# Will this change to a Trainium2 kernel pass its check?

The kernel runs 4 model parts in a row (moonenc, mixerb, ret350, qwenmoe) on the 8 cores of one Trainium2 chip. It is written with Tile and Bass and kept as a source tree under src/, which a build step joins into one file. The check builds it, runs it in the instruction-level simulator with the race detector on, and compares the outputs with a reference. The source before the change passes.

## The change

~~~diff
--- a/src/common/arena.py
+++ b/src/common/arena.py
@@ -5,7 +5,7 @@
 SMALL_MOONENC, SMALL_MIXERB, SMALL_RET350, SMALL_QWENMOE = 4608, 7168, 13824, 14336
 HAND = 19456
 WORK = 26752
-SPARE = WORK + 27 * 1024
+SPARE = WORK + 24192
 LAND = 60416
 LAND_MIXERB = LAND + 18944
 TABLES_RET350 = LAND + 22016
--- a/src/common/consts.py
+++ b/src/common/consts.py
@@ -9,11 +9,12 @@
         ("mv", [128, 8], F32),
     ]
 def build(nc, c):
+    nc.gpsimd.memset(c["minus_half"], -0.5)
     nc.gpsimd.memset(c["ones"], 1.0)
-    nc.gpsimd.memset(c["minus_half"], -0.5)
     nc.gpsimd.affine_select(
         c["ident"], c["ones"], pattern=[[-1, 128]], compare_op=ALU.is_equal, fill=0.0, base=0, channel_multiplier=1
     )
+def build_late(nc, c):
     nc.gpsimd.memset(c["pick"], 1.0)
     nc.gpsimd.affine_select(
         c["pick"], c["pick"], pattern=[[-1, 24], [0, 80]], compare_op=ALU.is_equal, fill=0.0, base=0, channel_multiplier=1
--- /dev/null
+++ b/src/common/warm.py
@@ -0,0 +1,8 @@
+def run(k, count, pair, half=1):
+    moving = k.c["ones"].unsqueeze(1).to_broadcast([128, 4, 128])
+    out = k.arena.bank(pair, half).rearrange("p (a b) -> p a b", a=4)
+    with k.tc.tile_critical(name="warm", done={(k.warm, 1): [k.c["ones"], k.arena.pairs[pair][:]]}):
+        for i in range(count):
+            mm = k.nc.tensor.matmul(out, k.c["ones"], moving, start=True, stop=True)
+        mm.then_inc(k.warm, 1)
+
--- a/src/mixerb/load.py
+++ b/src/mixerb/load.py
@@ -1,4 +1,4 @@
-from src.mixerb.config import OWN, TB, WIDTH
+from src.mixerb.config import OWN, WIDTH
 from src.moonenc.config import SEGMENTS
 def small(k, t):
     nc, ins = k.nc, k.ins
@@ -19,13 +19,14 @@
     for at, n, first in SEGMENTS:
         rows = ins["mixerb_w_tu0"][first : first + 8 * n, :].rearrange("(r t) f -> t r f", t=n)
         out.append((t["w_tu0"], t["w_tu0"][at : at + n], rows))
-    for at, n, first in SEGMENTS:
-        for b in range(TB):
-            cols = ins["mixerb_w_td0"][b * 128 : b * 128 + 128, first : first + 8 * n].rearrange("p (r t) -> p r t", t=n)
-            out.append((t["w_td0"], t["w_td0"][:, b, :, at : at + n], cols))
+    out.append((t["td_raw"], t["td_raw"], ins["mixerb_w_td0"].rearrange("(b p) n -> p b n", p=128)))
     out.append((t["w_c0up"], t["w_c0up"], ins["mixerb_w_c0up"].rearrange("(b p) n -> p b n", p=128)))
     return out
 def down(k, t):
     src = k.ins["mixerb_w_c0down"].rearrange("(b p) n -> p b n", p=128)
     return [(t["w_c0down"], t["w_c0down"][:, 6 * i : 6 * i + 6], src[:, 6 * i : 6 * i + 6]) for i in range(4)]
+def owner_order(k, t):
+    for at, n, first in SEGMENTS:
+        src = t["td_raw"][:, :, first : first + 8 * n].rearrange("p b (r t) -> p b r t", t=n)
+        k.nc.gpsimd.tensor_copy(t["w_td0"][:, :, :, at : at + n], src)
 
--- a/src/mixerb/plan.py
+++ b/src/mixerb/plan.py
@@ -35,6 +35,7 @@
     t = a.pack(arena.SMALL_MIXERB, arena.SMALL_RET350, SMALL)
     t |= a.pack(arena.HAND + 1664, arena.WORK, [("xm", [OWN, WIDTH], BF16), ("y1", [OWN, 1024], BF16)])
     t |= a.pack(arena.SLOT_C, arena.SLAB, WEIGHTS)
+    t |= a.pack(arena.SPARE + 5632, arena.LAND, [("td_raw", [128, TB, 8 * OWN], BF16)])
     t |= a.pack(arena.SLOT_A, arena.SLOT_B, [("w_c0down", [128, FB, WIDTH], BF16)])
     t |= a.pack(arena.WORK, arena.LAND, WORK)
     t |= a.pack(arena.LAND_MIXERB, arena.TABLES_RET350, LAND)
--- a/src/mixerb/run.py
+++ b/src/mixerb/run.py
@@ -3,6 +3,7 @@
 def prepare(k, t):
     k.nc.gpsimd.tensor_copy(t["gb32"][:, 0, :], t["g_c0"])
     k.nc.gpsimd.tensor_copy(t["gb32"][:, 1, :], t["b_c0"])
+    load.owner_order(k, t)
 def mix(k, t):
     rows.run(k, k.ticks[0], t)
     exchange.scatter(k, "rows", t["h_all"], t["hm"], "R p (S c) -> S p R c")
--- a/src/moonenc/load.py
+++ b/src/moonenc/load.py
@@ -1,9 +1,9 @@
 from concourse import bass
 from src.common.types import ALU
 from src.moonenc.config import HEAD, KB, SEGMENTS
-def tokens(k, engine, dst, name):
+def tokens(k, engine, pid, dst, name):
     for at, rows, first in SEGMENTS:
-        engine.dma_start(out=dst[at : at + rows, :], in_=k.ins[name][bass.ds(first + k.pid * rows, rows), :])
+        engine.dma_start(out=dst[at : at + rows, :], in_=k.ins[name][bass.ds(first + pid * rows, rows), :])
 def weights(k, w, i):
     out = []
     for n in ("w_k", "w_v", "w_q", "w_o", "w_up"):
@@ -24,7 +24,7 @@
         nc.vector.tensor_copy(c2[:, :, j], t["cos"])
     nc.vector.tensor_scalar(s2[:, :, 0], t["sin"], -1.0, None, op0=ALU.mult)
     nc.vector.tensor_copy(s2[:, :, 1], t["sin"])
-    nc.gpsimd.memset(t["qk"], 0.0)
-    nc.gpsimd.memset(t["qT"], 0.0)
-    nc.gpsimd.memset(t["v"].rearrange("p (h e) -> p h e", e=HEAD + 1)[:, :, HEAD], 1.0)
+    nc.vector.memset(t["qk"], 0.0)
+    nc.vector.memset(t["qT"], 0.0)
+    nc.vector.memset(t["v"].rearrange("p (h e) -> p h e", e=HEAD + 1)[:, :, HEAD], 1.0)
 
--- a/src/moonenc/normed.py
+++ b/src/moonenc/normed.py
@@ -1,18 +1,18 @@
 from src.common import norm, transposes
 from src.common.types import ALU
 from src.moonenc.config import EPS, KB, NB, OWN
-def run(k, s, t, gain):
+def run(k, s, t, x, gain):
     nc, a = k.nc, k.arena
     ps = a.bank16(0, 0)[0:KB, 0 : NB * OWN].rearrange("p (b t) -> p b t", t=OWN)
     done = {}
     with k.tc.tile_critical(name="normed", done=done):
-        norm.moments(k, s, [t["x"]], EPS, 0)
-        norm.apply(k, s, t["x"], t["h"], 1)
+        norm.moments(k, s, [x], EPS, 0)
+        norm.apply(k, s, x, t["h"], 1)
         nc.tensor.wait_ge(s.dve, 4)
         transposes.blocks(nc, ps, t["h"], k.c["ident"], KB).then_inc(s.pe, 1)
         nc.vector.wait_ge(s.pe, 1)
         nc.vector.tensor_tensor(t["hT"], ps, gain.unsqueeze(2).to_broadcast([KB, NB, OWN]), op=ALU.mult).then_inc(s.dve, 1)
-        done[s.dve, 5] = [t["x"], k.c["stats"], k.c["mv"], t["h"], t["hT"], t["gain"], a.pairs[0][:]]
+        done[s.dve, 5] = [x, k.c["stats"], k.c["mv"], t["h"], t["hT"], t["gain"], a.pairs[0][:]]
         done[s.pool, 1] = [k.c["mv"], k.c["minus_half"]]
         done[s.pe, 1] = [t["h"], k.c["ident"], a.pairs[0][:]]
 
--- a/src/moonenc/run.py
+++ b/src/moonenc/run.py
@@ -1,13 +1,19 @@
 from src.common import exchange
-from src.moonenc import attention, ffn, normed, output, qkv
-def project(k, t, w, i):
-    normed.run(k, k.ticks[0], t, t["gain"][:, 0, i, :])
+from src.moonenc import attention, ffn, load, normed, output, qkv
+def start(k, t):
+    normed.run(k, k.ticks[0], t, t["x16"], t["gain"][:, 0, 0, :])
+    load.tables(k, t)
+    k.nc.vector.tensor_copy(t["x"], t["x16"])
+def normed_rows(k, t, which, i):
+    normed.run(k, k.ticks[which], t, t["x"], t["gain"][:, which, i, :])
+def project(k, t, w):
     qkv.run(k, k.ticks[1], t, w)
+def send(k, t, w, i):
     exchange.gather(k, f"k{i}", w["k_all"], t["kT"], "R p f -> S p R f")
     exchange.gather(k, f"v{i}", w["v_all"], t["v"], "R (j i) e -> S (R i) j e", sizes={"i": 16})
 def finish(k, t, w, i, whole, to):
     attention.run(k, k.ticks[2], t, w)
     output.run(k, k.ticks[0], t, w)
-    normed.run(k, k.ticks[1], t, t["gain"][:, 1, i, :])
+    normed_rows(k, t, 1, i)
     ffn.run(k, k.ticks[2], t, w, i, whole, to)
 
--- a/src/ret350/load.py
+++ b/src/ret350/load.py
@@ -27,22 +27,20 @@
             at = bass.ds(half * 32 + 16 * u, 16)
             nc.vector.tensor_copy(dst[:, u], t[n + "_k"].rearrange("p (r g) -> p r g", g=64)[:, :, at])
     nc.vector.tensor_copy(t["ld"], t["ld16"])
-    nc.gpsimd.memset(t["foff"][:, 0:1], 0.0)
-    nc.gpsimd.memset(t["foff"][:, 1:2], 256.0)
-    off = t["foff"][:, bass.ds(half, 1)]
+    nc.gpsimd.iota(t["gap0"], pattern=[[16, 2], [32, 8], [1, 16]], base=0, channel_multiplier=0)
+    for g in range(4):
+        for f in range(2):
+            out = t["off0"][32 * g : 32 * g + 32, f, :]
+            nc.gpsimd.iota(out, pattern=[[-64, 4]], base=256 * f - 256 * (g % 2) - 32 * (g // 2), channel_multiplier=-1)
+    nc.vector.tensor_copy(t["gap1"], t["gap0"])
+    nc.vector.tensor_copy(t["off1"], t["off0"].rearrange("p f c -> p (f c)"))
+    nc.vector.tensor_copy(t["off"], t["off1"][:, bass.ds(half * 4, 4)])
     for c in range(4):
-        for g in range(4):
-            rows = slice(32 * g, 32 * g + 32)
-            for u in range(2):
-                out = t["gap0"][rows].rearrange("p (u r i) -> p u r i", u=2, i=16)[:, u]
-                first = 16 * u - 256 * (g % 2) - 32 * (g // 2) - 64 * c
-                nc.gpsimd.iota(out, pattern=[[32, 8], [1, 16]], base=first, channel_multiplier=-1)
-        fade = t["fade"][:, c, :]
-        nc.vector.tensor_copy(t["gap1"], t["gap0"])
+        fade, off = t["fade"][:, c, :], t["off"][:, c : c + 1]
         nc.vector.tensor_scalar(t["gap2"], t["gap1"], off, 0.0, op0=ALU.add, op1=ALU.max)
         nc.scalar.activation(fade, t["gap2"], ACT.Exp, scale=t["ld"])
-        nc.vector.tensor_scalar(t["gap2"], t["gap1"], off, 0.0, op0=ALU.add, op1=ALU.is_ge)
-        nc.vector.scalar_tensor_tensor(fade, t["gap2"], K_SCALE, fade, op0=ALU.mult, op1=ALU.mult)
+        nc.vector.tensor_scalar(t["gap3"], t["gap1"], off, 0.0, op0=ALU.add, op1=ALU.is_ge)
+        nc.vector.scalar_tensor_tensor(fade, t["gap3"], K_SCALE, fade, op0=ALU.mult, op1=ALU.mult)
     nc.gpsimd.memset(t["sel"], 0.0)
     by_row = k.c["ident"].rearrange("p (h f i) -> p f i h", h=4, f=2)
     with nc.allow_low_precision(reason="zeros and ones"):
--- a/src/ret350/plan.py
+++ b/src/ret350/plan.py
@@ -5,7 +5,9 @@
     ("rg16", [128, 2, NB], BF16),
     ("ld16", [128, 1], BF16),
     ("ld", [128, 1], F32),
-    ("foff", [128, 2], F32),
+    ("off0", [128, 2, 4], I32),
+    ("off1", [128, 8], F32),
+    ("off", [128, 4], F32),
     ("sel", [128, 2, OWN], BF16),
 ]
 SCRATCH = [
@@ -59,7 +61,8 @@
 def place(a):
     t = a.pack(arena.SMALL_RET350, arena.SMALL_QWENMOE, SMALL)
     t |= a.pack(arena.HAND + 5248, arena.WORK, [("y2", [OWN, WIDTH], BF16)])
-    t |= a.pack(arena.SPARE, arena.LAND, SCRATCH)
+    t |= a.pack(arena.SPARE, arena.SPARE + 5632, SCRATCH)
+    t["gap3"] = a.put("gap3", [128, Q], F32, arena.SPARE)
     t |= a.pack(arena.TABLES_RET350, arena.SLOT_A, TABLES)
     t |= a.pack(arena.SLOT_B, arena.SLOT_C, WEIGHTS)
     t |= a.pack(arena.SLOT_C, arena.SLAB, [("rw_up", [128, NB, FF], BF16)])
--- a/src/schedule.py
+++ b/src/schedule.py
@@ -1,4 +1,5 @@
-from src.common import arena, consts, exchange, stream, ticks
+from src.common import arena, consts, exchange, stream, ticks, warm
+from src.common.types import ACT
 from src.mixerb import load as mixerb_load
 from src.mixerb import plan as mixerb_plan
 from src.mixerb import run as mixerb
@@ -18,8 +19,7 @@
         self.tc, self.nc, self.ins, self.outs = tc, tc.nc, ins, outs
         self.arena = arena.Arena(self.nc)
         self.c = self.arena.pack(arena.CONST, arena.SMALL_MOONENC, consts.plan())
-        self.pid = self.nc.partition_id()
-        self.half = self.pid % 2
+        self.warm = tc.alloc_semaphore("warm")
         self.landed = {}
         self.ticks, self.ring = ticks.alloc(tc), stream.ring(tc)
         self.rows = exchange.rows_buffers(self.nc, {"y0": [80, 416], "y1": [80, 768], "y2": [64, 1024]})
@@ -35,23 +35,33 @@
         nc = k.nc
         l0, l1 = (moonenc_load.weights(k, w, i) for i, w in enumerate(layers))
         stream.issue(k, nc.scalar, l0[0:3], 0)
-        moonenc_load.tokens(k, nc.sync, me["x16"], "moonenc_x")
-        moonenc_load.tokens(k, nc.scalar, me["cos"], "moonenc_cos")
-        moonenc_load.tokens(k, nc.scalar, me["sin"], "moonenc_sin")
+        k.pid = nc.sync.partition_id()
+        moonenc_load.tokens(k, nc.sync, k.pid, me["x16"], "moonenc_x")
+        pid = nc.scalar.partition_id()
+        moonenc_load.tokens(k, nc.scalar, pid, me["cos"], "moonenc_cos")
+        moonenc_load.tokens(k, nc.scalar, pid, me["sin"], "moonenc_sin")
         moonenc_load.small(k, me)
         consts.build(nc, k.c)
-        moonenc_load.tables(k, me)
-        nc.vector.tensor_copy(me["x"], me["x16"])
-        moonenc.project(k, me, layers[0], 0)
+        nc.scalar.activation(k.c["mv"][:, 7:8], k.c["minus_half"][:, 0:1], ACT.Exp)
+        warm.run(k, 16, 3)
+        moonenc.start(k, me)
+        warm.run(k, 8, 3)
+        moonenc.project(k, me, layers[0])
+        moonenc.send(k, me, layers[0], 0)
+        consts.build_late(nc, k.c)
+        warm.run(k, 24, 3)
         stream.issue(k, nc.sync, l0[3:] + l1[0:3], 3, after="v0")
         mixerb_load.small(k, mx)
         ret350_load.small(k, rt)
         qwenmoe_load.small(k, qw)
         stream.issue(k, nc.sync, l1[3:], 9)
         moonenc.finish(k, me, layers[0], 0, me["x"], me["x"])
-        moonenc.project(k, me, layers[1], 1)
+        moonenc.normed_rows(k, me, 0, 1)
+        moonenc.project(k, me, layers[1])
+        moonenc.send(k, me, layers[1], 1)
         stream.issue(k, nc.sync, mixerb_load.weights(k, mx) + mixerb_load.down(k, mx)[0:3], 12, after="v1")
         mixerb.prepare(k, mx)
+        k.half = nc.vector.partition_id() % 2
         ret350_load.tables(k, rt)
         qwenmoe_load.tables(k, qw)
         moonenc.finish(k, me, layers[1], 1, mx["xm"], mx["xm"][:, 0:416])
@@ -61,10 +71,9 @@
         mixerb.mlp(k, mx)
         exchange.store_rows(k, "y0", mx["xm"][:, 0:416], k.outs[0])
         ret350.project(k, rt, mx["y1"])
-        stream.issue(k, nc.sync, ret350_load.weights(k, rt, ("w_up",)), 34, after="hr")
+        stream.issue(k, nc.sync, ret350_load.weights(k, rt, ("w_up", "w_down")), 34, after="hr")
         ret350.retain(k, rt)
-        stream.issue(k, nc.sync, ret350_load.weights(k, rt, ("w_down",)), 35, after="po")
-        stream.issue(k, nc.sync, qwenmoe_load.weights(k, qw), 36)
+        stream.issue(k, nc.sync, qwenmoe_load.weights(k, qw), 36, after="po")
         ret350.finish(k, rt, mx["y1"])
         exchange.store_rows(k, "y1", mx["y1"][:, 0:768], k.outs[1])
         qwenmoe_load.fold(k, qw)
~~~

## Review

The change moves SPARE, adds a warm semaphore and splits partition_id by engine. How does src/common/arena.py place tensors, and what are SPARE, LAND and the PSUM pairs before the change?

~~~text
$ cat -n src/common/arena.py | sed -n '1,43p'
1	import math
2	from src.common.types import BF16, BYTES, F32
3	SLAB = 207 * 1024
4	CONST = 0
5	SMALL_MOONENC, SMALL_MIXERB, SMALL_RET350, SMALL_QWENMOE = 4608, 7168, 13824, 14336
6	HAND = 19456
7	WORK = 26752
8	SPARE = WORK + 27 * 1024
9	LAND = 60416
10	LAND_MIXERB = LAND + 18944
11	TABLES_RET350 = LAND + 22016
12	SLOT_A = 90240
13	SLOT_B = SLOT_A + 37440
14	SLOT_C = SLOT_B + 37440
15	class Arena:
16	    def __init__(self, nc):
17	        self.nc = nc
18	        self.base = -(-nc.sbuf_base // 64) * 64
19	        nc.alloc_sbuf_tensor("slab", [128, (SLAB + 64) // 2], BF16)
20	        self.pairs = [nc.alloc_psum_tensor(f"pair{i}", [128, 1024], F32) for i in range(4)]
21	    def put(self, name, shape, dtype, offset):
22	        assert offset % 32 == 0, (name, offset)
23	        assert offset + math.prod(shape[1:]) * BYTES[dtype] <= SLAB, (name, offset)
24	        flat = self.nc.alloc_sbuf_tensor_at(
25	            name, [shape[0], math.prod(shape[1:])], dtype, offset=self.base + offset
26	        )
27	        return flat[:] if len(shape) == 2 else split(flat[:], shape[1:])
28	    def pack(self, base, limit, rows):
29	        out, at = {}, base
30	        for name, shape, dtype in rows:
31	            out[name] = self.put(name, shape, dtype, at)
32	            at += -(-math.prod(shape[1:]) * BYTES[dtype] // 32) * 32
33	        assert at <= limit, (base, at, limit)
34	        return out
35	    def bank(self, pair, half=None):
36	        t = self.pairs[pair]
37	        return split(t[:], [2, 512]) if half is None else t[:, half * 512 : half * 512 + 512]
38	    def bank16(self, pair, half):
39	        return self.bank(pair, half).bitcast(BF16)
40	def split(ap, dims):
41	    names = "abcdef"[: len(dims)]
42	    sizes = dict(zip(names, dims))
43	    return ap.rearrange(f"p ({' '.join(names)}) -> p {' '.join(names)}", **sizes)
~~~

arena.py puts SPARE at WORK plus 27 * 1024 before the change. Which ret350 tensors lie from SPARE on and in WORK?

~~~text
$ cat -n src/ret350/plan.py | sed -n '1,73p'
1	from src.common import arena
2	from src.common.types import BF16, F32, I32
3	from src.ret350.config import FB, FF, HALF, NB, OWN, Q, QK, TOKENS, V, WIDTH
4	SMALL = [
5	    ("rg16", [128, 2, NB], BF16),
6	    ("ld16", [128, 1], BF16),
7	    ("ld", [128, 1], F32),
8	    ("foff", [128, 2], F32),
9	    ("sel", [128, 2, OWN], BF16),
10	]
11	SCRATCH = [
12	    ("gap0", [128, Q], I32),
13	    ("gap1", [128, Q], F32),
14	    ("gap2", [128, Q], F32),
15	    ("trig", [128, 2, 4, HALF], BF16),
16	]
17	TABLES = [
18	    ("cos_k", [HALF, TOKENS], BF16),
19	    ("sin_k", [HALF, TOKENS], BF16),
20	    ("cos_q", [HALF, Q], BF16),
21	    ("sin_q", [HALF, Q], BF16),
22	    ("fade", [128, 4, Q], F32),
23	]
24	WEIGHTS = [
25	    ("rw_q", [128, NB, QK], BF16),
26	    ("rw_k", [128, NB, QK], BF16),
27	    ("rw_v", [128, NB, V], BF16),
28	    ("rw_g", [128, NB, V], BF16),
29	    ("rw_o", [128, 4, WIDTH], BF16),
30	]
31	ROWS = [
32	    ("hk", [128, NB, TOKENS], BF16),
33	    ("hq", [128, NB, Q], BF16),
34	]
35	WORK = [
36	    ("vv", [128, 4, V], BF16),
37	    ("th", [128, 2, V], F32),
38	    ("sg", [128, 2, V], BF16),
39	    ("rp", [128, 4, Q], BF16),
40	    ("rss", [OWN, 8], F32),
41	    ("hrT", [128, NB, OWN], BF16),
42	    ("q2", [128, 2, Q], BF16),
43	    ("k2", [128, 2, TOKENS], BF16),
44	]
45	TURN = [
46	    ("ta", [128, TOKENS], F32),
47	    ("tb", [128, TOKENS], F32),
48	]
49	LATE = [
50	    ("m", [128, 2, V], BF16),
51	    ("mT", [128, 4, Q], BF16),
52	    ("po", [128, 2 * WIDTH], BF16),
53	    ("rhid", [128, FB, OWN], BF16),
54	]
55	LAND = [
56	    ("hr_all", [128, 8, NB * OWN], BF16),
57	    ("po_all", [128, 2 * WIDTH], BF16),
58	]
59	def place(a):
60	    t = a.pack(arena.SMALL_RET350, arena.SMALL_QWENMOE, SMALL)
61	    t |= a.pack(arena.HAND + 5248, arena.WORK, [("y2", [OWN, WIDTH], BF16)])
62	    t |= a.pack(arena.SPARE, arena.LAND, SCRATCH)
63	    t |= a.pack(arena.TABLES_RET350, arena.SLOT_A, TABLES)
64	    t |= a.pack(arena.SLOT_B, arena.SLOT_C, WEIGHTS)
65	    t |= a.pack(arena.SLOT_C, arena.SLAB, [("rw_up", [128, NB, FF], BF16)])
66	    t |= a.pack(arena.SLOT_A, arena.SLOT_B, [("rw_down", [128, FB, WIDTH], BF16)])
67	    t |= a.pack(arena.WORK, arena.WORK + 12288, ROWS)
68	    t |= a.pack(arena.WORK, arena.WORK + 12288, LATE)
69	    turns = arena.LAND - 4096
70	    t |= a.pack(arena.WORK + 12288, turns, WORK) | a.pack(turns, arena.LAND, TURN)
71	    t |= a.pack(turns, arena.LAND, [("hr", [OWN, WIDTH], BF16), ("sq", [OWN, WIDTH], BF16)])
72	    t |= a.pack(arena.LAND, arena.LAND_MIXERB, LAND)
73	    return t
~~~

arena.py gives the WORK region without owners. Which moonenc tensors lie in WORK, up to the new SPARE?

~~~text
$ cat -n src/moonenc/plan.py | sed -n '1,54p'
1	from src.common import arena
2	from src.common.types import BF16, F32
3	from src.moonenc.config import CHUNKS, FB, FF, HEAD, HEADS, KB, NB, OWN, PAIRS, ROT, WIDTH
4	WEIGHTS = [
5	    ("w_q", [KB, NB, WIDTH], BF16),
6	    ("w_k", [KB, NB, WIDTH], BF16),
7	    ("w_v", [KB, NB, WIDTH], BF16),
8	    ("w_o", [KB, NB, WIDTH], BF16),
9	    ("w_up", [KB, NB, FF], BF16),
10	    ("w_down", [128, FB, WIDTH], BF16),
11	]
12	SMALL = [
13	    ("cos", [OWN, ROT // 2], BF16),
14	    ("sin", [OWN, ROT // 2], BF16),
15	    ("turn_c", [OWN, ROT], F32),
16	    ("turn_s", [OWN, ROT], F32),
17	    ("gain", [KB, 2, 2, NB], BF16),
18	    ("b_up", [FB, 2, 128], BF16),
19	    ("b_down", [1, 2, WIDTH], BF16),
20	]
21	HAND = [
22	    ("x", [OWN, WIDTH], F32),
23	]
24	WORK = [
25	    ("x16", [OWN, WIDTH], BF16),
26	    ("h", [OWN, WIDTH], BF16),
27	    ("hT", [KB, NB, OWN], BF16),
28	    ("qk", [OWN, 2, HEADS, 64], BF16),
29	    ("t1", [OWN, HEADS, ROT], F32),
30	    ("t2", [OWN, HEADS, ROT], F32),
31	    ("qT", [128, PAIRS, 2 * OWN], BF16),
32	    ("kT", [128, PAIRS * OWN], BF16),
33	    ("v", [OWN, HEADS * (HEAD + 1)], BF16),
34	    ("keys", [128, CHUNKS, PAIRS, 128], BF16),
35	    ("nmax", [128, 8], F32),
36	    ("diag", [128, 5, 128], BF16),
37	    ("pT", [128, CHUNKS, HEADS * OWN], BF16),
38	    ("rsum", [OWN, HEADS], F32),
39	    ("hid", [128, FB, OWN], BF16),
40	]
41	LAND = [
42	    ("k_all", [128, 8, PAIRS * OWN], BF16),
43	    ("v_all", [128, CHUNKS, HEADS * (HEAD + 1)], BF16),
44	]
45	def place(a):
46	    t = a.pack(arena.SMALL_MOONENC, arena.SMALL_MIXERB, SMALL)
47	    t |= a.pack(arena.HAND, arena.WORK, HAND)
48	    t |= a.pack(arena.WORK, arena.SPARE, WORK)
49	    layers = []
50	    for i, slot in enumerate((arena.SLOT_A, arena.SLOT_B)):
51	        w = a.pack(slot, slot + 37440, [(f"{n}{i}", s, d) for n, s, d in WEIGHTS])
52	        land = a.pack(arena.LAND + i * 9472, arena.LAND_MIXERB, [(f"{n}{i}", s, d) for n, s, d in LAND])
53	        layers.append({n[:-1]: ap for n, ap in (w | land).items()})
54	    return t, layers
~~~

The moonenc plan page shows WORK packed up to SPARE, and the change has td_raw wanting SPARE plus 5632 to LAND. With which widths do the config files turn the shapes of moonenc, mixerb and ret350 into bytes?

~~~text
$ grep -rnE '^[A-Z0-9_, ]+ = ' src
src/qwenmoe/config.py:1:TOKENS = 256
src/qwenmoe/config.py:2:WIDTH = 2048
src/qwenmoe/config.py:3:HALF_WIDTH = 1024
src/qwenmoe/config.py:4:OWN = 32
src/qwenmoe/config.py:5:HEADS = 2
src/qwenmoe/config.py:6:HEAD = 128
src/qwenmoe/config.py:7:ROT = 64
src/qwenmoe/config.py:8:COLS = 256
src/qwenmoe/config.py:9:NB = 8
src/qwenmoe/config.py:10:EPS = 1e-06
src/qwenmoe/config.py:11:SCALE = 0.088388348
src/qwenmoe/config.py:12:MASK = -(2.0**100)
src/qwenmoe/config.py:13:_ALL = ("core_a", "core_b", "hbm")
src/qwenmoe/config.py:14:SPLIT = {"qwenmoe_" + n: (None, _ALL) for n in ("w_q", "w_k", "w_v", "w_o")}
src/qwenmoe/plan.py:4:SMALL = [
src/qwenmoe/plan.py:17:WEIGHTS = [
src/qwenmoe/plan.py:23:FOLD = [
src/qwenmoe/plan.py:29:WORK = [
src/qwenmoe/plan.py:50:LAND = [
src/mixerb/config.py:1:TOKENS = 640
src/mixerb/config.py:2:WIDTH = 768
src/mixerb/config.py:3:FIRST = 416
src/mixerb/config.py:4:OWN = 80
src/mixerb/config.py:5:CH = 96
src/mixerb/config.py:6:TF = 384
src/mixerb/config.py:7:TB = 3
src/mixerb/config.py:8:FF = 3072
src/mixerb/config.py:9:FB = 24
src/mixerb/config.py:10:NB = 6
src/mixerb/config.py:11:EPS = 1e-06
src/mixerb/config.py:12:GROUPS = [(0, 6), (6, 12), (12, 18), (18, 24)]
src/mixerb/config.py:13:SPLIT = {}
src/mixerb/plan.py:4:SMALL = [
src/mixerb/plan.py:15:WEIGHTS = [
src/mixerb/plan.py:20:WORK = [
src/mixerb/plan.py:30:LAND = [
src/ret350/config.py:1:TOKENS = 512
src/ret350/config.py:2:WIDTH = 1024
src/ret350/config.py:3:FIRST = 768
src/ret350/config.py:4:OWN = 64
(115 lines in all)
~~~

schedule.py calls the ret350 tables right after mixerb.prepare, and the change rebuilds the fade table. Which formulas, engines and tiles does src/ret350/load.py use for gap0, gap1, off and fade?

~~~text
$ cat -n src/ret350/load.py | sed -n '1,51p'
1	from concourse import bass
2	from src.common.types import ACT, ALU, AX
3	from src.ret350.config import HALF, K_SCALE, Q
4	def small(k, t):
5	    nc, ins = k.nc, k.ins
6	    with nc.allow_non_contiguous_dma(reason="columns, once"):
7	        for j, n in enumerate(("g_a", "g_m")):
8	            nc.sync.dma_start(out=t["rg16"][:, j, :], in_=ins["ret350_" + n].rearrange("(b p) -> p b", p=128))
9	        nc.sync.dma_start(out=t["ld16"], in_=ins["ret350_log_decay"].rearrange("(o n) -> o n", o=1).to_broadcast([128, 1]))
10	    for j, n in enumerate(("cos", "sin")):
11	        nc.sync.dma_start(out=t["trig"][:, j], in_=ins["ret350_" + n].rearrange("(c p) n -> p c n", p=128))
12	def weights(k, t, names):
13	    return [(t["r" + n], t["r" + n], k.ins["ret350_" + n].rearrange("(b p) n -> p b n", p=128)) for n in names]
14	def tables(k, t):
15	    nc, a = k.nc, k.arena
16	    half = k.half
17	    for j, n in enumerate(("cos", "sin")):
18	        ps = a.bank16(0, j)[:, 0:512]
19	        for c in range(4):
20	            nc.tensor.transpose(ps[:, c * 128 : c * 128 + 128], t["trig"][:, j, c, :], k.c["ident"])
21	        dst = t[n + "_k"].rearrange("p (r f t) -> p f r t", f=2, t=32)
22	        for f in range(2):
23	            nc.vector.tensor_copy(dst[:, f], ps.rearrange("p (f r t) -> p f r t", f=2, t=32)[:, f])
24	        src = t[n + "_k"].rearrange("p (r g) -> p r g", g=64)[:, :, bass.ds(half * 32, 32)]
25	        dst = t[n + "_q"].rearrange("p (u r i) -> p u r i", u=2, i=16)
26	        for u in range(2):
27	            at = bass.ds(half * 32 + 16 * u, 16)
28	            nc.vector.tensor_copy(dst[:, u], t[n + "_k"].rearrange("p (r g) -> p r g", g=64)[:, :, at])
29	    nc.vector.tensor_copy(t["ld"], t["ld16"])
30	    nc.gpsimd.memset(t["foff"][:, 0:1], 0.0)
31	    nc.gpsimd.memset(t["foff"][:, 1:2], 256.0)
32	    off = t["foff"][:, bass.ds(half, 1)]
33	    for c in range(4):
34	        for g in range(4):
35	            rows = slice(32 * g, 32 * g + 32)
36	            for u in range(2):
37	                out = t["gap0"][rows].rearrange("p (u r i) -> p u r i", u=2, i=16)[:, u]
38	                first = 16 * u - 256 * (g % 2) - 32 * (g // 2) - 64 * c
39	                nc.gpsimd.iota(out, pattern=[[32, 8], [1, 16]], base=first, channel_multiplier=-1)
40	        fade = t["fade"][:, c, :]
41	        nc.vector.tensor_copy(t["gap1"], t["gap0"])
42	        nc.vector.tensor_scalar(t["gap2"], t["gap1"], off, 0.0, op0=ALU.add, op1=ALU.max)
43	        nc.scalar.activation(fade, t["gap2"], ACT.Exp, scale=t["ld"])
44	        nc.vector.tensor_scalar(t["gap2"], t["gap1"], off, 0.0, op0=ALU.add, op1=ALU.is_ge)
45	        nc.vector.scalar_tensor_tensor(fade, t["gap2"], K_SCALE, fade, op0=ALU.mult, op1=ALU.mult)
46	    nc.gpsimd.memset(t["sel"], 0.0)
47	    by_row = k.c["ident"].rearrange("p (h f i) -> p f i h", h=4, f=2)
48	    with nc.allow_low_precision(reason="zeros and ones"):
49	        for u in range(2):
50	            out = t["sel"][:, u].rearrange("p (f u i) -> p u f i", f=2, u=2)[:, u]
51	            nc.vector.tensor_reduce(out, by_row, axis=AX.X, op=ALU.add)
~~~

The printed lines leave out the other config values, and ret350/load.py takes k.half at line 16. Who else in src uses pid or half registers, which become sync-only and vector-only in the change?

~~~text
$ grep -rnE 'k\.pid|k\.half|bass\.ds\(|partition_id|memset\(|SPARE|SEGMENTS = |Q = |HALF = |TOKENS = ' src
src/qwenmoe/config.py:1:TOKENS = 256
src/qwenmoe/output.py:5:    at = bass.ds((k.pid % 4) * COLS, COLS)
src/qwenmoe/load.py:28:    nc.gpsimd.memset(t["mask"], 0.0)
src/mixerb/config.py:1:TOKENS = 640
src/schedule.py:21:        self.pid = self.nc.partition_id()
src/ret350/config.py:1:TOKENS = 512
src/ret350/config.py:6:HALF = 128
src/ret350/config.py:8:Q = 256
src/ret350/config.py:15:SEGMENTS = [(0, 32, 0), (32, 32, 256)]
src/ret350/head.py:64:        at = bass.ds(k.half * 32 + 16 * u, 16)
src/ret350/plan.py:62:    t |= a.pack(arena.SPARE, arena.LAND, SCRATCH)
src/ret350/load.py:16:    half = k.half
src/ret350/load.py:24:        src = t[n + "_k"].rearrange("p (r g) -> p r g", g=64)[:, :, bass.ds(half * 32, 32)]
src/ret350/load.py:27:            at = bass.ds(half * 32 + 16 * u, 16)
src/ret350/load.py:30:    nc.gpsimd.memset(t["foff"][:, 0:1], 0.0)
src/ret350/load.py:31:    nc.gpsimd.memset(t["foff"][:, 1:2], 256.0)
src/ret350/load.py:32:    off = t["foff"][:, bass.ds(half, 1)]
src/ret350/load.py:46:    nc.gpsimd.memset(t["sel"], 0.0)
src/common/arena.py:8:SPARE = WORK + 27 * 1024
src/common/consts.py:12:    nc.gpsimd.memset(c["ones"], 1.0)
src/common/consts.py:13:    nc.gpsimd.memset(c["minus_half"], -0.5)
src/common/consts.py:17:    nc.gpsimd.memset(c["pick"], 1.0)
src/moonenc/config.py:2:TOKENS = 640
src/moonenc/config.py:16:SEGMENTS = [(0, 32, 128), (32, 32, 384), (64, 16, 0)]
src/moonenc/plan.py:48:    t |= a.pack(arena.WORK, arena.SPARE, WORK)
src/moonenc/load.py:6:        engine.dma_start(out=dst[at : at + rows, :], in_=k.ins[name][bass.ds(first + k.pid * rows, rows), :])
src/moonenc/load.py:27:    nc.gpsimd.memset(t["qk"], 0.0)
src/moonenc/load.py:28:    nc.gpsimd.memset(t["qT"], 0.0)
src/moonenc/load.py:29:    nc.gpsimd.memset(t["v"].rearrange("p (h e) -> p h e", e=HEAD + 1)[:, :, HEAD], 1.0)
~~~

What sizes does src/moonenc/config.py give for the WORK bytes that now must end at 24192?

~~~text
$ cat -n src/moonenc/config.py | sed -n '1,17p'
1	LAYERS = 2
2	TOKENS = 640
3	WIDTH = 416
4	HEADS = 8
5	HEAD = 52
6	ROT = 32
7	FF = 1664
8	EPS = 1e-05
9	SCALE = 0.138675049
10	OWN = 80
11	KB = 104
12	NB = 4
13	FB = 13
14	PAIRS = 4
15	CHUNKS = 5
16	SEGMENTS = [(0, 32, 128), (32, 32, 384), (64, 16, 0)]
17	SPLIT = {}
~~~

moonenc WORK sums to 24128 bytes against 24192. The ret350 plan page lacks the values of Q and HALF, which decide whether SCRATCH fits in 5632 bytes. What does src/ret350/config.py set?

~~~text
$ cat -n src/ret350/config.py | sed -n '1,24p'
1	TOKENS = 512
2	WIDTH = 1024
3	FIRST = 768
4	OWN = 64
5	QK = 256
6	HALF = 128
7	V = 512
8	Q = 256
9	NB = 8
10	FF = 2048
11	FB = 16
12	EPS_RMS = 1e-06
13	EPS_LN = 1e-05
14	K_SCALE = 0.0625
15	SEGMENTS = [(0, 32, 0), (32, 32, 256)]
16	_HEAD = ("core_a", "core_b")
17	SPLIT = {
18	    "ret350_w_q": (None, _HEAD),
19	    "ret350_w_k": (None, _HEAD),
20	    "ret350_w_v": (None, _HEAD),
21	    "ret350_w_g": (None, _HEAD),
22	    "ret350_w_o": (_HEAD, None),
23	    "ret350_log_decay": (_HEAD,),
24	}
~~~

Registers made by nc.sync and nc.vector replace the all-engine ones. Which engine reads k.pid in qwenmoe/output.py around line 5?

~~~text
$ grep -rnE '\bat\b|engine|dma_start|partition|tensor_copy\(t\["(vq|rp|hq)|nc\.(scalar|gpsimd|sync|vector)\.\w+\(.*\bat\b' src/qwenmoe/output.py
5:    at = bass.ds((k.pid % 4) * COLS, COLS)
7:        k.nc.sync.dma_start(out=t["res"][:, u, :], in_=rows[4 * u : 4 * u + 4, 32:64, at])
~~~

ret350/head.py line 64 slices with k.half, which the change makes a vector register. Which engine executes the instruction that uses that slice?

~~~text
$ cat -n src/ret350/head.py | sed -n '18,77p'
18	            for b in range(NB):
19	                mm = nc.tensor.matmul(qps[:, j, 0:Q], parity(t["rw_q"], j)[:, b], t["hq"][:, b, :], start=b == 0, stop=b == NB - 1)
20	        mm.then_inc(s.pe, 1)
21	        for c, ps in enumerate(vps):
22	            for b in range(NB):
23	                lhs = t["hk"][:, b, c * 128 : c * 128 + 128]
24	                mm = nc.tensor.matmul(ps, lhs, t["rw_v"][:, b, :], start=b == 0, stop=b == NB - 1)
25	            mm.then_inc(s.pe, 1)
26	            nc.scalar.wait_ge(s.pe, 3 + c)
27	            nc.scalar.copy(t["vv"][:, c, :], ps).then_inc(s.act, 1)
28	        turn(nc, s, t, kps, t["k2"], "k", TOKENS, 1, 10)
29	        turn(nc, s, t, qps, t["q2"], "q", Q, 2, 16)
30	        nc.tensor.wait_ge(s.dve, 22)
31	        for c in range(4):
32	            ps = kps[:, c // 2, (c % 2) * Q : (c % 2) * Q + Q]
33	            for j in range(2):
34	                lhs = t["k2"][:, j, c * 128 : c * 128 + 128]
35	                mm = nc.tensor.matmul(ps, lhs, t["q2"][:, j, :], start=c % 2 == 0 and j == 0, stop=j == 1, skip_group_check=True)
36	            if c % 2 == 1:
37	                mm.then_inc(s.pe, 1)
38	        for u in range(2):
39	            for b in range(NB):
40	                lhs = t["hq"][:, b, u * 128 : u * 128 + 128]
41	                mm = nc.tensor.matmul(qps[:, u, :], lhs, t["rw_g"][:, b, :], start=b == 0, stop=b == NB - 1)
42	            mm.then_inc(s.pe, 1)
43	        for half in range(2):
44	            nc.vector.wait_ge(s.pe, 7 + half)
45	            out = t["rp"][:, 2 * half : 2 * half + 2, :].rearrange("p c q -> p (c q)")
46	            fade = t["fade"][:, 2 * half : 2 * half + 2, :].rearrange("p c q -> p (c q)")
47	            nc.vector.tensor_tensor(out, kps[:, half, :], fade, op=ALU.mult).then_inc(s.dve, 1)
48	        for u in range(2):
49	            nc.scalar.wait_ge(s.pe, 9 + u)
50	            nc.scalar.activation(t["th"][:, u, :], qps[:, u, :], ACT.Tanh, scale=0.5).then_inc(s.act, 1)
51	            nc.vector.wait_ge(s.act, 5 + u)
52	            nc.vector.scalar_tensor_tensor(t["sg"][:, u, :], t["th"][:, u, :], 1.0, qps[:, u, :], op0=ALU.add, op1=ALU.mult).then_inc(s.dve, 1)
53	        done[s.act, 6] = [t["vv"], t["th"], *(p[:] for p in a.pairs)]
54	        done[s.pe, 10] = [*(t[n] for n in ("rw_k", "rw_q", "rw_v", "rw_g", "hk", "hq", "k2", "q2")), *(p[:] for p in a.pairs)]
55	        tables = ("cos_k", "sin_k", "cos_q", "sin_q", "fade")
56	        done[s.dve, 26] = [*(t[n] for n in ("hr_all", "hk", "hq", "k2", "q2", "ta", "tb", "rp", "sg", "th", *tables)), *(p[:] for p in a.pairs)]
57	def spread(k, s, t):
58	    nc = k.nc
59	    src = t["hr_all"].rearrange("p r (b g) -> p b r g", b=NB)
60	    for b in range(NB):
61	        nc.vector.tensor_copy(t["hk"][:, b].rearrange("p (r g) -> p r g", g=OWN), src[:, b]).then_inc(s.dve, 1)
62	    dst = t["hq"].rearrange("p b (u r i) -> p u b r i", u=2, i=16)
63	    for u in range(2):
64	        at = bass.ds(k.half * 32 + 16 * u, 16)
65	        nc.vector.tensor_copy(dst[:, u], src[:, :, :, at]).then_inc(s.dve, 1)
66	def parity(w, j):
67	    return w.rearrange("p b (n two) -> p b two n", two=2)[:, :, j, :]
68	def turn(nc, s, t, ps, out, which, n, pe, dve):
69	    c, sn = t["cos_" + which], t["sin_" + which]
70	    ta, tb = t["ta"][:, 0:n], t["tb"][:, 0:n]
71	    nc.vector.wait_ge(s.pe, pe)
72	    for j, last in ((0, ALU.subtract), (1, ALU.add)):
73	        nc.vector.wait_ge(s.dve, dve + 3 * j)
74	        nc.vector.tensor_tensor(ta, ps[:, j, 0:n], c, op=ALU.mult).then_inc(s.dve, 1)
75	        nc.vector.tensor_tensor(tb, ps[:, 1 - j, 0:n], sn, op=ALU.mult).then_inc(s.dve, 1)
76	        nc.vector.wait_ge(s.dve, dve + 3 * j + 2)
77	        nc.vector.tensor_tensor(out[:, j, :], ta, tb, op=last).then_inc(s.dve, 1)
~~~

head.py uses k.half on nc.vector at line 65 and output.py uses k.pid on nc.sync at line 7, so both registers sit on their engines. Where do docs describe tile_critical's done and how its semaphores are reused?

~~~text
$ grep -rnE 'tile_critical|done=|manual_schedule|alloc_sbuf_tensor_at|overlap' docs
(library or docs, not printed)
~~~

The grep pointed to docs/trainium-docs/programming-models/02-tile.md lines 118 to 160. Do those lines order entry of a section, aliases such as gap0 and gap3, and reuse of one semaphore like warm?

~~~text
$ cat -n docs/trainium-docs/programming-models/02-tile.md | sed -n '116,172p'
(library or docs, not printed)
~~~

For sections with done=, 02-tile.md line 147 counts values from the section's entry. Line 154 takes two tensors that alloc_sbuf_tensor_at placed on shared bytes under different names as aliases, unless the kernel builds its own SBTensorHandle for one, and has Tile order accesses to them like overlapping accesses to one tensor, in code that is in no body and where a body begins or ends. The shape rule for iota stays open. Does the changed kernel pass the check?

## Verdict

1. Memory: moonenc WORK takes 24128 bytes of the new 24192. SCRATCH takes 3 * 1024 + 2048 = 5120 of 5632. td_raw starts at 26752 + 24192 + 5632 = 56576 and its 3840 bytes end at 60416, which is LAND. Later owners of those bytes (ret350 ta, tb, hr, sq) are placed by alloc_sbuf_tensor_at under other names, so they are aliases of td_raw by 02-tile.md line 154, and Tile orders accesses to them in code that is in no body and where a section's body begins or ends.
2. gap3 lies on gap0. gap1 is copied from gap0 before the first write of gap3, and the alias rule orders that pair.
3. Registers: k.pid is read on nc.sync (output.py line 7), k.half on nc.vector (head.py line 65, ret350/load.py). Tokens get the register of their own engine.
4. With done=, counts start at section entry (line 147). warm uses its own semaphore and lists ones and pair 3.
5. owner_order on GpSimd waits for td_raw, whose load needs v1 and no later GpSimd work. SEGMENTS give the same columns.
6. fade has the same terms as before, split between gap0 and off0.
7. Weightiest open risk: a build refusal of the flat gap0 with a three-dim pattern. It was not closed by a line; it is likely accepted.

Forecast: passes.

## The check

~~~text
tile_stack_moonenc_mixerb_ret350_qwenmoe.py: 43 modules, 1481 lines
Relative error of output 0 in the simulator: 4.083e-03
Relative error of output 1 in the simulator: 4.950e-03
Relative error of output 2 in the simulator: 7.362e-03
Relative error of output 3 in the simulator: 8.137e-03
1 passed
~~~

## What the pass rests on

The run passed, with relative errors of 4.083e-03 to 8.137e-03 on the four outputs, so the build accepted the flat iota and the bf16 norm input. Does the change rest on td_raw starting above SCRATCH, where trig waits for the ret350 tables?

src/mixerb/plan.py puts td_raw at SPARE + 5632, above SCRATCH, in which trig fills SPARE + 3072 to SPARE + 5120. ret350_load.small fills trig early, mixerb's stream fills td_raw after v1, and ret350_load.tables transposes trig later. At SPARE + 1280, td_raw's 3840 bytes end at SPARE + 5120 and cover trig. Tile orders the two writes as aliases but brings no bytes back, so the transposes on nc.tensor read bytes last written through td_raw. The failure should be a bad read.

~~~diff
--- a/src/mixerb/plan.py
+++ b/src/mixerb/plan.py
@@ -35,7 +35,7 @@
     t = a.pack(arena.SMALL_MIXERB, arena.SMALL_RET350, SMALL)
     t |= a.pack(arena.HAND + 1664, arena.WORK, [("xm", [OWN, WIDTH], BF16), ("y1", [OWN, 1024], BF16)])
     t |= a.pack(arena.SLOT_C, arena.SLAB, WEIGHTS)
-    t |= a.pack(arena.SPARE + 5632, arena.LAND, [("td_raw", [128, TB, 8 * OWN], BF16)])
+    t |= a.pack(arena.SPARE + 1280, arena.LAND, [("td_raw", [128, TB, 8 * OWN], BF16)])
     t |= a.pack(arena.SLOT_A, arena.SLOT_B, [("w_c0down", [128, FB, WIDTH], BF16)])
     t |= a.pack(arena.WORK, arena.LAND, WORK)
     t |= a.pack(arena.LAND_MIXERB, arena.TABLES_RET350, LAND)
~~~

The build should go through, and the simulator should stop at a transpose in ret350/load.py that reads trig, with a message that its bytes are potentially conflicting with or last written by td_raw.

~~~text
tile_stack_moonenc_mixerb_ret350_qwenmoe.py: 43 modules, 1481 lines
Relative error of output 0 in the simulator: 4.083e-03
Relative error of output 1 in the simulator: 4.950e-03
Relative error of output 2 in the simulator: 6.319e-01
Relative error of output 3 in the simulator: 6.294e-01
E   AssertionError: relative error 6.318993e-01 > 2e-2 in output 2
E   assert 0.6318992664171705 < 0.02
1 failed
~~~

## Why

The change puts td_raw at SPARE + 5632 in src/mixerb/plan.py, above SCRATCH, whose 5120 bytes end with trig. ret350_load.small fills trig early, the mixerb stream fills td_raw after v1, and ret350_load.tables reads trig later. With td_raw moved to SPARE + 1280, across trig, outputs 0 and 1 kept their errors, while outputs 2 and 3 rose to 6.319e-01 and 6.294e-01. That td_raw then also covers gap2 and part of gap1 is not tested apart, but tables writes both before reading them. The runs do not isolate warm, the engine registers or gap3.

The try slipped at the symptom: no bad read was reported, and the run failed at the comparison.

In the versions that passed, no mixerb weight load covered trig between its fill and its last read; where one did, outputs 2 and 3 went wrong.

Read before the verdict: src/common/arena.py:1-43, src/ret350/plan.py:1-73, src/moonenc/plan.py:1-54, src/ret350/load.py:1-51, src/moonenc/config.py:1-17, src/ret350/config.py:1-24, src/ret350/head.py:18-77, docs/trainium-docs/programming-models/02-tile.md:116-172.
